# Will this change to a Trainium2 kernel pass its check?

The kernel runs 3 model parts in a row (fastc, vitl, phimoe) on the 8 cores of one Trainium2 chip. It is written with Tile and Bass and kept as a source tree under src/, which a build step joins into one file. The check builds it, runs it in the instruction-level simulator with the race detector on, and compares the outputs with a reference. The source before the change passes.

## The change

~~~diff
--- a/src/common/memory.py
+++ b/src/common/memory.py
@@ -80,6 +80,7 @@
     "vl_c": (2048, "enter", "enter"),
     "vl_rinv": (209536, "enter", "vattend"),
     "vl_up2": (12288, "enter", "enter"),
+    "ph_gb_rows": (27648, "enter", "keys"),
     "vl_b_up": (12544, "enter", "mlp"),
     "vl_PT0": (2048, "vattend", "vattend"),
     "vl_PT1": (6144, "vattend", "vattend"),
@@ -88,6 +89,8 @@
     "vl_xr": (24576, "enter", "project"),
     "vl_b_down": (35840, "vattend", "project"),
     "ph_cols": (210752, "keys", "pattend"),
+    "ph_gb": (210784, "keys", "pattend"),
+    "ph_own_rows": (211904, "keys", "leave"),
     "ident32": (210944, "keys", "pattend"),
     "ph_mask": (211456, "keys", "pattend"),
     "ph_tiles16": (211520, "keys", "keys"),
@@ -113,6 +116,7 @@
     "ph_last_hid": (60928, "mlp", "mlp"),
     "ph_share": (12800, "mlp", "pattend"),
     "ph_shares": (22528, "mlp", "pattend"),
+    "ph_y1T": (12288, "pattend", "leave"),
     "vl_y10": (10240, "pattend", "leave"),
     "ph_xT": (15680, "pattend", "pattend"),
     "ph_c": (15936, "pattend", "pattend"),
@@ -122,7 +126,6 @@
     "ph_cn": (16768, "pattend", "pattend"),
     "ph_scaled": (17280, "pattend", "pattend"),
     "ph_hT": (18304, "pattend", "pattend"),
-    "ph_res": (18816, "pattend", "leave"),
     "ph_raw": (18944, "pattend", "pattend"),
     "ph_qk": (19104, "pattend", "pattend"),
     "ph_vT": (19264, "pattend", "pattend"),
--- a/src/phimoe/attend.py
+++ b/src/phimoe/attend.py
@@ -65,7 +65,7 @@
         made = mix(m, h, own, Pn, v_new)
         done.at(m.pe.now(), m.const.ident, h.shares, h.avg, h.ones, h.diag, h.xT, h.sq, h.hT, h.wq, h.wk, h.wv, h.rot, h.raw, h.qk, h.keys, h.sT, h.ident32,
                 h.Pn, h.vT, h.v_new, h.PT, h.PT_new, h.values, m.arena.pairs[3])
-        done.at(made, h.xT, h.c, h.sq, h.res, h.root, h.diag, h.ident32, h.cn, h.cols.cols, h.scaled, h.hT, h.raw, h.qk, h.sT, h.s_new, h.mask, h.stats,
+        done.at(made, h.xT, h.c, h.sq, h.y1T, h.root, h.diag, h.ident32, h.cn, h.gb, h.scaled, h.hT, h.raw, h.qk, h.sT, h.s_new, h.mask, h.stats,
                 h.P, h.Pn, h.PT, h.PT_new, h.mix, m.arena.pairs[3])
         done.act = [h.vT, h.v_new, h.P, h.s_new, h.stats, m.const.half, m.arena.pairs[3]]
         done.pool = [h.root, m.const.half]
--- a/src/phimoe/leave.py
+++ b/src/phimoe/leave.py
@@ -11,13 +11,13 @@
     nc, pe, act = m.nc, m.pe, m.act
     ps = m.arena.bank(6)[0:ROWS, 0:256]
     with section(m, "ph_leave") as done:
-        for j in range(2):
-            nc.tensor.matmul(ps[:, 128 * j : 128 * j + 128], lhsT=h.res[:, j, :], rhs=m.const.ident[:, :], start=j == 0, stop=False)
+        for k in range(8):
+            nc.tensor.matmul(ps[:, k:256:8], lhsT=h.y1T[:, k, :], rhs=h.own_rows[:, :], start=k == 0, stop=False)
         for k in range(16):
             t = nc.tensor.matmul(ps, lhsT=h.mixT[:, k, :], rhs=h.wo[:, k, :], start=False, stop=k == 15)
         act.wait(pe.did(t))
         act.did(nc.scalar.copy(out=h.y2[:, :], in_=ps))
-        done.pe = [h.res, h.mixT, h.wo, m.const.ident, m.arena.pairs[3]]
+        done.pe = [h.y1T, h.own_rows, h.mixT, h.wo, m.arena.pairs[3]]
         done.act = [h.y2, m.arena.pairs[3]]
 def mix_to_all(h):
     return to_all(h.mix_all[:, :, :], h.mix[:, :], "R p f -> S p R f")
--- a/src/phimoe/prepare.py
+++ b/src/phimoe/prepare.py
@@ -12,13 +12,19 @@
         dve.did(g.memset(h.ones[:, :], 1.0))
         for j in range(4):
             self.tiles = dve.did(g.tensor_copy(out=h.tiles16[:, j, :], in_=c.ident[0:OWN, 0:OWN]))
+        dve.did(g.tensor_copy(out=h.own_rows[:, :], in_=c.ident[:, m.ds((m.pid_dve & 3) * 32, 32)]))
+        ps = m.arena.bank16(4)[:, 64:96].rearrange("p (k r) -> p k r", r=4)
+        for k in range(8):
+            last = nc.tensor.transpose(ps[:, k, :], h.gb_rows[:, k:1024:8], c.ident[0:4, 0:4])
+        dve.wait(m.pe.did(last))
+        self.gb = dve.did(g.tensor_copy(out=h.gb[:, :, :], in_=ps))
         dve.wait(h.cols.turn(m, 5))
         dve.wait(dve.did(g.tensor_scalar(h.rot[:, :], c.ident[:, :], cos, None, ALU.mult)))
         dve.did(g.tensor_scalar(h.rot[0:64, 64:128], c.ident[0:64, 0:64], sin[0:64, :], None, ALU.mult))
         dve.did(g.tensor_scalar(h.rot[64:128, 0:64], c.minus[64:128, 64:128], sin[64:128, :], None, ALU.mult))
     def mask(self, m, h):
         nc, pe, dve, ps = m.nc, m.pe, m.dve, m.arena.bank(4)[0:64, 0:OWN]
-        pe.wait(self.tiles)
+        pe.wait(self.tiles, self.gb)
         dve.wait(pe.did(nc.tensor.matmul(ps, lhsT=h.tiles16[:, :, :].rearrange("b h c -> b (h c)"), rhs=m.const.ident[0:OWN, 0:OWN], start=True, stop=True)))
         dve.did(nc.vector.tensor_scalar(h.mask[:, :], ps, 1.0, 1e30, ALU.subtract, ALU.mult))
 def turn_keys(m, h, blocks):
@@ -36,7 +42,7 @@
 def prepare(m, h):
     with section(m, "ph_prepare") as done:
         Constants(m, h).mask(m, h)
-        done.pe = [h.cols.rows, h.tiles16, m.const.ident, m.arena.pairs[2]]
-        done.dve = [h.ones, h.cols.cols, h.mask, h.rot, h.tiles16, m.const.ident, m.const.minus, m.arena.pairs[2]]
+        done.pe = [h.cols.rows, h.gb_rows, h.tiles16, m.const.ident, m.arena.pairs[2]]
+        done.dve = [h.ones, h.gb, h.own_rows, h.cols.cols, h.mask, h.rot, h.tiles16, m.const.ident, m.const.minus, m.arena.pairs[2]]
         done.pool = [h.ident32, h.avg, h.root, m.const.ident]
 
--- a/src/phimoe/rows.py
+++ b/src/phimoe/rows.py
@@ -21,7 +21,7 @@
     by_row = lambda x: x.unsqueeze(1).to_broadcast(one)
     dve.wait(dve.did(nc.vector.tensor_tensor(h.c[:, :, :], h.xT[:, :, :], by_row(mean), ALU.subtract)))
     squares = dve.did(nc.vector.tensor_tensor(h.sq[:, :, :], h.c[:, :, :], h.c[:, :, :], ALU.mult))
-    dve.did(nc.vector.tensor_copy(out=h.res[:, :, :], in_=y1[:, m.ds((m.pid_dve & 3) * 2, 2), :]))
+    dve.did(nc.vector.tensor_copy(out=h.y1T[:, :, :], in_=y1))
     own.up(2)
     var = m.arena.bank(7)[0:OWN, 32:33]
     pe.wait(squares)
@@ -37,7 +37,7 @@
     pe.wait(diag)
     dve.wait(pe.did(nc.tensor.matmul(roots, lhsT=h.ones[:, :], rhs=h.diag[:, :], start=True, stop=True)))
     dve.wait(dve.did(nc.vector.tensor_tensor(h.cn[:, :, :], h.c[:, :, :], by_row(roots), ALU.mult)))
-    gain, bias = (h.cols.cols[:, 16 * j : 16 * j + 16].rearrange("p (c k) -> p c k", c=2).unsqueeze(3).to_broadcast(wide) for j in range(2))
+    gain, bias = (h.gb[:, :, 2 * j : 2 * j + 2].rearrange("p k c -> p c k").unsqueeze(3).to_broadcast(wide) for j in range(2))
     dve.wait(dve.did(nc.vector.tensor_tensor(h.scaled[:, :, :, :], h.cn[:, :, :].unsqueeze(1).to_broadcast(wide), gain, ALU.mult)))
     t = dve.did(nc.vector.tensor_tensor(h.hT[:, :, :, :], h.scaled[:, :, :, :], bias, ALU.add))
     own.down(42)
--- a/src/phimoe/state.py
+++ b/src/phimoe/state.py
@@ -7,7 +7,9 @@
 class Phimoe:
     def __init__(self, m, stream):
         at, i = m.arena.at, m.ins
-        self.cols = Columns(m, "ph", [(k, i["phimoe_" + k]) for k in ("g_a", "b_a")], spare=2)
+        self.cols = Columns(m, "ph", [], spare=2)
+        self.gb_rows, self.gb = at("ph_gb_rows", [4, 1024], BF16), at("ph_gb", [128, 8, 4], F32)
+        self.own_rows = at("ph_own_rows", [128, 32], BF16)
         self.ident32 = at("ident32", [128, 128], F32)
         self.mask = at("ph_mask", [64, OWN], F32)
         self.tiles16 = at("ph_tiles16", [OWN, 4, OWN], BF16)
@@ -30,7 +32,7 @@
         self.diag = at("ph_diag", [OWN, OWN], F32)
         self.ones = at("ph_ones", [OWN, 128], F32)
         self.cn = at("ph_cn", [128, 8, OWN], F32)
-        self.res = at("ph_res", [128, 2, ROWS], BF16)
+        self.y1T = at("ph_y1T", [128, 8, ROWS], BF16)
         self.scaled = at("ph_scaled", [128, 2, 8, OWN], F32)
         self.hT = at("ph_hT", [128, 2, 8, OWN], BF16)
         self.raw = at("ph_raw", [128, 5, OWN], BF16)
@@ -49,13 +51,20 @@
         self.mixT = at("ph_mixT", [128, 16, ROWS], BF16)
         self.y2 = at("ph_y2", [ROWS, 256], BF16)
         self.y2_all = at("ph_y2_all", [ROWS, 2048], BF16)
-        self.wq = stream.add_at("ph_wq", 16, RING_AT + 7 * SLOT, i["phimoe_w_q"])
-        self.wk, self.wv, self.wo = (stream.add_at("ph_w" + c, s, RING_AT + b, i["phimoe_w_" + c], "kv") for c, s, b in (("k", 17, 0), ("v", 17, 4096), ("o", 18, 8192)))
+        self.wq, self.wk, self.wv = (self.weight(m, stream, k, s, b, i["phimoe_w_" + k]) for k, s, b in (("q", 16, 7 * SLOT), ("k", 17, 0), ("v", 17, 4096)))
+        self.wo = stream.add_at("ph_wo", 18, RING_AT + 8192, i["phimoe_w_o"])
+    @staticmethod
+    def weight(m, stream, k, slot, inner, src):
+        t = m.arena.on("ph_w" + k, [128, 16, src.shape[1]], BF16, RING_AT + inner)
+        stream.load("ph_w" + k, slot, t, [(t[:, :, :].rearrange("p (c k) n -> p c (k n)", c=2), src.rearrange("(c p k) n -> p c (k n)", p=128, k=8))], "q" if k == "q" else "kv")
+        return t
     def load_small(self, batch, m):
         q, i, r = m.nc.sync, m.ins, self.cols.n - 2
         table = m.nc.inline_tensor(m.np.array([[r == 7] for r in range(8)], dtype="float32"), name="ph_last_core")
         batch.load(q, self.flag, (self.flag[:, :], table[m.ds(m.pid, 1), :].to_broadcast([128, 1])))
         self.cols.load(batch, q, [(self.cols.rows[r + j : r + j + 1, c : c + 64], i[k]) for j, k in enumerate(("phimoe_cos", "phimoe_sin")) for c in (0, 64)])
+    def load_late(self, batch, q, ins):
+        batch.load(q, self.gb_rows, *[(self.gb_rows[2 * j : 2 * j + 2, :], ins["phimoe_" + k].rearrange("(c n) -> c n", c=2)) for j, k in enumerate(("g_a", "b_a"))])
     def load(self, m, done):
         for t, k in ((self.keys, "phimoe_k_past"), (self.values, "phimoe_v_past")):
             batch = Batch(m, done, k)
--- a/src/schedule.py
+++ b/src/schedule.py
@@ -57,7 +57,7 @@
     with opened(m, outs, 2, "aside") as cc:
         cc.point_to_point(m, plan, outs)
     stream.start(7, 13, 14)
-    v.load_late(m)
+    v.load_late(m, h)
     with opened(m, [v.mix_got[:, :, :]], 1) as cc:
         vl_attend.attend(m, v)
         cc.send(vl_attend.to_owners(v))
--- a/src/vitl/last.py
+++ b/src/vitl/last.py
@@ -17,7 +17,7 @@
         done.at(pe.now(), h.last_got, v.up[0])
         x = m.arena.bank(7)[:, 0:256]
         for k in range(8):
-            last = nc.tensor.transpose(x[:, ROWS * k : ROWS * k + ROWS], v.xb[rows, 128 * k : 128 * k + 128], h.ident32[rows, rows])
+            last = nc.tensor.transpose(x[:, ROWS * k : ROWS * k + ROWS], v.xb[rows, k:1024:8], h.ident32[rows, rows])
         dve.wait(pe.did(last))
         kept = dve.did(nc.vector.tensor_scalar(h.last_x[:, :], x, h.flag[:, 0:1], None, ALU.mult))
         own.up(1)
@@ -25,7 +25,7 @@
         share = m.arena.bank(6)[:, 128:384]
         for k in range(8):
             for j in range(4):
-                last = nc.tensor.matmul(share[:, ROWS * k : ROWS * k + ROWS], lhsT=v.down[0][:, j, 128 * k : 128 * k + 128], rhs=h.last_hid[:, j, :], start=j == 0, stop=j == 3)
+                last = nc.tensor.matmul(share[:, ROWS * k : ROWS * k + ROWS], lhsT=v.down[0][:, j, k:1024:8], rhs=h.last_hid[:, j, :], start=j == 0, stop=j == 3)
         dve.wait(pe.did(last), kept)
         made = dve.did(nc.vector.scalar_tensor_tensor(h.share[:, :], share, 1 / SLOPE, h.last_x[:, :], ALU.mult, ALU.add))
         done.at(pe.now(), v.xb, h.ident32, v.down[0], h.last_hid, m.arena.pairs[3])
--- a/src/vitl/state.py
+++ b/src/vitl/state.py
@@ -53,11 +53,12 @@
         rows = lambda k, h: ins[f"vitl_{k}_a"][512 * h : 512 * h + 512].rearrange("(p k) -> p k", k=4)
         batch.load(q, self.gb16, *[(self.gb16[:, j, 4 * h : 4 * h + 4], rows(k, h)) for j, k in enumerate("gb") for h in range(2)])
         batch.load(q, self.bv, (self.bv[:, :], ins["vitl_b_v"].unsqueeze(0)))
-    def load_late(self, m):
+    def load_late(self, m, h):
         q, i = m.nc.sync, m.ins
         with section(m, "vl_load_late") as done:
             batch = Batch(m, done, "late")
             batch.load(q, self.b_o, (self.b_o[0:1, :], i["vitl_b_o"].unsqueeze(0)))
             batch.load(q, self.b_down, (self.b_down[:, :], i["vitl_b_down"].unsqueeze(0).to_broadcast([128, 1024])))
+            h.load_late(batch, q, i)
             batch.end()
 
~~~

## Review

The change moves the phimoe gain and bias to ph_gb_rows and ph_gb, replaces ph_res by ph_y1T and ph_own_rows, and permutes the feature order. Which later tiles lie at 27648, 210784, 211904 and 12288 during their stages, and how does src/common/memory.py check overlaps?

~~~text
$ cat -n src/common/memory.py | sed -n '80,159p'
80	    "vl_c": (2048, "enter", "enter"),
81	    "vl_rinv": (209536, "enter", "vattend"),
82	    "vl_up2": (12288, "enter", "enter"),
83	    "vl_b_up": (12544, "enter", "mlp"),
84	    "vl_PT0": (2048, "vattend", "vattend"),
85	    "vl_PT1": (6144, "vattend", "vattend"),
86	    "vl_mix_send": (18432, "vattend", "project"),
87	    "vl_mix_got": (20480, "vattend", "mlp"),
88	    "vl_xr": (24576, "enter", "project"),
89	    "vl_b_down": (35840, "vattend", "project"),
90	    "ph_cols": (210752, "keys", "pattend"),
91	    "ident32": (210944, "keys", "pattend"),
92	    "ph_mask": (211456, "keys", "pattend"),
93	    "ph_tiles16": (211520, "keys", "keys"),
94	    "ph_rot": (211648, "keys", "pattend"),
95	    "ph_avg": (14912, "keys", "pattend"),
96	    "ph_ones": (15168, "keys", "pattend"),
97	    "vl_mixT": (22528, "project", "project"),
98	    "vl_xb": (31744, "project", "leave"),
99	    "vl_n_stats": (37888, "project", "project"),
100	    "vl_n_mv": (27648, "project", "project"),
101	    "vl_n_rstd": (27680, "project", "project"),
102	    "vl_shift": (27712, "project", "project"),
103	    "vl_n_xn0": (38016, "project", "project"),
104	    "vl_hT": (40096, "project", "pattend"),
105	    "ph_last_send": (59392, "project", "mlp"),
106	    "vl_down3": (43008, "keys", "leave"),
107	    "ph_last_got": (28672, "project", "mlp"),
108	    "vl_hid0": (2048, "mlp", "leave"),
109	    "vl_hid1": (4096, "mlp", "leave"),
110	    "vl_hid2": (6144, "mlp", "leave"),
111	    "vl_hid3": (8192, "mlp", "leave"),
112	    "ph_last_x": (59904, "mlp", "mlp"),
113	    "ph_last_hid": (60928, "mlp", "mlp"),
114	    "ph_share": (12800, "mlp", "pattend"),
115	    "ph_shares": (22528, "mlp", "pattend"),
116	    "vl_y10": (10240, "pattend", "leave"),
117	    "ph_xT": (15680, "pattend", "pattend"),
118	    "ph_c": (15936, "pattend", "pattend"),
119	    "ph_sq": (16448, "pattend", "pattend"),
120	    "ph_diag": (16704, "pattend", "pattend"),
121	    "ph_root": (13312, "keys", "pattend"),
122	    "ph_cn": (16768, "pattend", "pattend"),
123	    "ph_scaled": (17280, "pattend", "pattend"),
124	    "ph_hT": (18304, "pattend", "pattend"),
125	    "ph_res": (18816, "pattend", "leave"),
126	    "ph_raw": (18944, "pattend", "pattend"),
127	    "ph_qk": (19104, "pattend", "pattend"),
128	    "ph_vT": (19264, "pattend", "pattend"),
129	    "ph_v_new": (19296, "pattend", "pattend"),
130	    "ph_sT": (19552, "pattend", "pattend"),
131	    "ph_s_new": (20064, "pattend", "pattend"),
132	    "ph_P": (20128, "pattend", "pattend"),
133	    "ph_Pn": (21216, "pattend", "pattend"),
134	    "ph_PT": (21760, "pattend", "pattend"),
135	    "ph_PT_new": (22016, "pattend", "pattend"),
136	    "ph_stats": (22144, "pattend", "pattend"),
137	    "ph_mix": (22176, "pattend", "leave"),
138	    "ph_mix_all": (26624, "pattend", "leave"),
139	    "vl_y11": (10752, "pattend", "leave"),
140	    "vl_y12": (11264, "leave", "leave"),
141	    "vl_y13": (11776, "leave", "leave"),
142	    "vl_y14": (12032, "leave", "leave"),
143	    "ph_mixT": (13376, "leave", "leave"),
144	    "ph_y2": (14400, "leave", "leave"),
145	    "ph_y2_all": (27648, "leave", "leave"),
146	}
147	def verify(sizes):
148	    index = STAGES.index
149	    spans = [(name, at, at + sizes[name], index(held[i]), index(held[i + 1])) for name, (at, *held) in PLAN.items() for i in range(0, len(held), 2)]
150	    for i, (name, lo, hi, first, last) in enumerate(spans):
151	        assert hi <= RING_AT or lo >= FIXED_AT + SLOT and hi <= SLAB, name
152	        for other, lo2, hi2, first2, last2 in spans[i + 1 :]:
153	            apart = hi <= lo2 or hi2 <= lo or last < first2 or last2 < first
154	            assert apart, f"{name} and {other} want the same bytes at the same time"
~~~

The diff and the listing together put ph_y1T at 12288 before ph_share at 12800, ph_gb between ph_cols at 210752 and ident32 at 210944, and ph_own_rows after ph_rot. The overlap check is by bytes and stages. The lines so far leave the helper definitions unseen. Where are the stream methods load and add_at, Batch and the section helper defined in src?

~~~text
$ grep -rnE '^ *(class|def) ' src/common
src/common/warm.py:1:def idle_matmul(m, out):
src/common/warm.py:4:def stay_warm(m, n, free=None, bank=0):
src/common/warm.py:8:def keep_warm(m, n, bank=0):
src/common/arena.py:4:class Arena:
src/common/arena.py:5:    def __init__(self, nc):
src/common/arena.py:10:    def at(self, name, shape, dtype):
src/common/arena.py:16:    def on(self, name, shape, dtype, offset):
src/common/arena.py:19:    def check(self):
src/common/arena.py:22:    def bank(self, i):
src/common/arena.py:24:    def bank16(self, i):
src/common/engines.py:2:class Line:
src/common/engines.py:3:    def __init__(self, sem, engine):
src/common/engines.py:5:    def did(self, ins):
src/common/engines.py:9:    def wait(self, *ticks):
src/common/engines.py:17:    def now(self):
src/common/engines.py:19:class Done:
src/common/engines.py:20:    def __init__(self):
src/common/engines.py:22:    def at(self, tick, *tensors):
src/common/engines.py:26:def section(m, name):
src/common/engines.py:40:def whole(t):
src/common/engines.py:42:class Banks:
src/common/engines.py:43:    def __init__(self, m, banks):
src/common/engines.py:45:    def take(self):
src/common/engines.py:50:    def give(self, b, tick):
src/common/stream.py:4:def hold(m, tensors):
src/common/stream.py:7:class Batch:
src/common/stream.py:8:    def __init__(self, m, done, name):
src/common/stream.py:10:    def load(self, queue, tensor, *moves):
src/common/stream.py:15:    def end(self):
src/common/stream.py:17:class Stream:
src/common/stream.py:18:    def __init__(self, m):
src/common/stream.py:20:    def add(self, name, slot, inner, src, group=None):
src/common/stream.py:24:    def place(self, name, slot, inner, k, n):
src/common/stream.py:26:    def add_at(self, name, slot, offset, src, group=None):
src/common/stream.py:30:    def load(self, name, slot, tensor, moves, group=None):
src/common/stream.py:32:    def start(self, *slots, behind=()):
src/common/stream.py:37:    def emit(self, done, *slots, first=None):
src/common/stream.py:52:    def sem(self, slot, group):
src/common/machine.py:7:class Machine:
src/common/machine.py:8:    def __init__(self, tc, ins, outs):
(89 lines in all)
~~~

wo keeps add_at but without a group named "kv" in the changed text, and wq moves to group "q". The grep placed Stream in src/common/stream.py. How does the stream key its semaphores by slot and group, and does dropping "kv" for wo alter a wait?

~~~text
$ cat -n src/common/stream.py | sed -n '1,60p'
1	from src.common.engines import section, whole
2	from src.common.memory import RING, RING_AT, SLOT
3	from src.common.names import BF16
4	def hold(m, tensors):
5	    if tensors:
6	        m.nc.sync.keepalive_nop([m.nc.sync.lower_ap(whole(t)) for t in tensors])
7	class Batch:
8	    def __init__(self, m, done, name):
9	        self.done, self.sem, self.count, self.tensors = done, m.tc.alloc_semaphore("in_" + name), 0, []
10	    def load(self, queue, tensor, *moves):
11	        for out, src in moves:
12	            queue.dma_start(out=out, in_=src).then_inc(self.sem, 16)
13	        self.count += 16 * len(moves)
14	        self.tensors.append(tensor)
15	    def end(self):
16	        self.done.more[(self.sem, self.count)] = self.tensors
17	class Stream:
18	    def __init__(self, m):
19	        self.m, self.loads, self.sems = m, {}, {}
20	    def add(self, name, slot, inner, src, group=None):
21	        t = self.place(name, slot, inner, src.shape[0] // 128, src.shape[1])
22	        self.load(name, slot, t, [(t[:, :, :], src.rearrange("(k p) n -> p k n", p=128))], group)
23	        return t
24	    def place(self, name, slot, inner, k, n):
25	        return self.m.arena.on(name, [128, k, n], BF16, RING_AT + (slot % RING) * SLOT + inner)
26	    def add_at(self, name, slot, offset, src, group=None):
27	        t = self.m.arena.on(name, [128, src.shape[0] // 128, src.shape[1]], BF16, offset)
28	        self.load(name, slot, t, [(t[:, :, :], src.rearrange("(k p) n -> p k n", p=128))], group)
29	        return t
30	    def load(self, name, slot, tensor, moves, group=None):
31	        self.loads.setdefault(slot, []).append((group or name, tensor, moves))
32	    def start(self, *slots, behind=()):
33	        with section(self.m, "load") as done:
34	            hold(self.m, behind)
35	            self.emit(done, *slots)
36	            next(iter(done.more.values())).extend(behind)
37	    def emit(self, done, *slots, first=None):
38	        for s in slots:
39	            groups = {}
40	            for group, tensor, moves in self.loads.pop(s):
41	                groups.setdefault(group, []).append((tensor, moves))
42	            for n, (group, loads) in enumerate(groups.items()):
43	                if first is not None and n >= first:
44	                    self.loads.setdefault(s, []).extend((group, *load) for load in loads)
45	                    continue
46	                sem, count = self.sem(s, group), 0
47	                for tensor, moves in loads:
48	                    for out, src in moves:
49	                        self.m.nc.sync.dma_start(out=out, in_=src).then_inc(sem, 16)
50	                        count += 16
51	                done.more[(sem, count)] = [tensor for tensor, _ in loads]
52	    def sem(self, slot, group):
53	        place, groups = slot % RING, self.sems.setdefault(slot % RING, {})
54	        names = groups.setdefault(slot, [])
55	        if group not in names:
56	            names.append(group)
57	        n = names.index(group)
58	        if (place, n) not in self.sems:
59	            self.sems[place, n] = self.m.tc.alloc_semaphore(f"in_{place}_{n}")
60	        return self.sems[place, n]
~~~

The group names serve as an index per slot, so wo under its own name in slot 18 still takes index 0 if it stands alone there; wk and wv keep "kv". In which order do the sections of the kernel run, and where do prepare, load_late and the keys stage stand?

~~~text
$ cat -n src/schedule.py | sed -n '1,80p'
1	from src.common.exchange import in_written_order, on_core_0, opened
2	from src.common.names import BF16, SP
3	from src.common.stream import Stream
4	from src.fastc import attend as fc_attend
5	from src.fastc.conv import conv
6	from src.fastc.config import EPS
7	from src.fastc.ffn import ffn, then_norm
8	from src.fastc.final import rows_plan, second_group, store_rows, then_out, to_next, turn_out
9	from src.fastc.qkv import queries_keys, to_heads, values, values_to_heads
10	from src.fastc.start import Meanwhile, load_small, other_diagonals, start
11	from src.fastc.state import Fastc
12	from src.phimoe import attend as ph_attend
13	from src.phimoe.leave import collect, leave, mix_to_all, y2_of_all
14	from src.phimoe.prepare import prepare, turn_keys
15	from src.phimoe.rows import shares_to_all
16	from src.phimoe.state import Phimoe
17	from src.vitl import attend as vl_attend
18	from src.vitl.config import PIECES
19	from src.vitl.enter import enter
20	from src.vitl.fold import Fold, fold_bias_now
21	from src.vitl.last import last_mlp
22	from src.vitl.mlp import Own, rest
23	from src.vitl.project import last_to_all, project, turn_bias
24	from src.vitl.state import Vitl
25	def fastc(m, f, v, h, stream):
26	    start(m, f, stream)
27	    ffn(m, f, f.xin, "f1", f.f1up, f.f1down, Meanwhile(m, f), then_norm(m, f, EPS), 3)
28	    with opened(m, [f.qT[0:64, :], f.kT[0:64, :]], 2) as cc:
29	        queries_keys(m, f)
30	        cc.send(*to_heads(f))
31	    with opened(m, [f.V[:, :, 0:64]], 3, "values") as cc:
32	        values(m, f)
33	        cc.send(*values_to_heads(f))
34	    other_diagonals(m, f)
35	    stream.start(3, 4, 5, 6, behind=(f.kT, f.V))
36	    with opened(m, [f.mix_got[0:84, :, :]], 1) as cc:
37	        fc_attend.attend(m, f)
38	        cc.send(fc_attend.to_owners(f))
39	    stream.start(8, 9, behind=(f.mix_got,))
40	    load_small(m, f, v, h)
41	    with opened(m, [c[:, :, :, :] for c in v.c_all], 2) as cc:
42	        conv(m, f)
43	        stream.start(10, 11)
44	        ffn(m, f, f.x, "f2", f.f2up, f.f2down, Fold(m, v), then_out(m, f), 5)
45	        turn_out(m, f, 0)
46	        cc.send(to_next(f, v, 0))
47	        second_group(m, f)
48	        fold_bias_now(m, v)
49	        turn_keys(m, h, (0, 1))
50	        turn_out(m, f, 1)
51	        cc.send(to_next(f, v, 1))
52	def vitl(m, f, v, h, stream, y0_all):
53	    turn_bias(m, v)
54	    enter(m, v)
55	    stream.start(12, behind=v.c_all)
56	    plan, outs = rows_plan(f, v, y0_all)
57	    with opened(m, outs, 2, "aside") as cc:
58	        cc.point_to_point(m, plan, outs)
59	    stream.start(7, 13, 14)
60	    v.load_late(m)
61	    with opened(m, [v.mix_got[:, :, :]], 1) as cc:
62	        vl_attend.attend(m, v)
63	        cc.send(vl_attend.to_owners(v))
64	    store_rows(m, f, y0_all)
65	    prepare(m, h)
66	    turn_keys(m, h, (2, 3))
67	    stream.start(15, behind=(v.mix_got,))
68	    own = Own(m, v)
69	    with opened(m, [h.last_got[:, :, :]], 1, "last") as cc:
70	        project(m, v, h)
71	        last_to_all(m, h, cc)
72	    with opened(m, [h.shares[:, :, :]], 1) as cc:
73	        last_mlp(m, v, h, own)
74	        cc.send(shares_to_all(h))
75	    stream.start(16, 17, 18, behind=(h.shares,))
76	    return own
77	def phimoe(m, v, h, own):
78	    store = m.nc.sync.dma_start
79	    rows = m.outs[1][:, :].rearrange("(r p) f -> p r f", p=128)
80	    def y1_out(i):
~~~

Slots 16 to 18 start together at src/schedule.py line 75; load_late at line 60 precedes prepare at line 65. How does section in src/common/engines.py turn the done lists into waits between sections?

~~~text
$ cat -n src/common/engines.py | sed -n '1,60p'
1	from contextlib import contextmanager
2	class Line:
3	    def __init__(self, sem, engine):
4	        self.engine, self.sem, self.n, self.seen = engine, sem, 0, {}
5	    def did(self, ins):
6	        ins.then_inc(self.sem, 1)
7	        self.n += 1
8	        return self, self.n
9	    def wait(self, *ticks):
10	        for tick in ticks:
11	            if tick is None:
12	                continue
13	            line, n = tick
14	            if self.seen.get(line, 0) < n:
15	                self.engine.wait_ge(line.sem, n)
16	                self.seen[line] = n
17	    def now(self):
18	        return self, self.n
19	class Done:
20	    def __init__(self):
21	        self.pe, self.act, self.dve, self.pool, self.more = [], [], [], [], {}
22	    def at(self, tick, *tensors):
23	        line, n = tick
24	        self.more.setdefault((line.sem, n), []).extend(tensors)
25	@contextmanager
26	def section(m, name):
27	    lines = {"pe": m.pe, "act": m.act, "dve": m.dve, "pool": m.pool}
28	    for line in lines.values():
29	        line.n, line.seen = 0, {}
30	    done, table = Done(), {}
31	    with m.tc.tile_critical(name=name, done=table):
32	        yield done
33	        for key, line in lines.items():
34	            tensors = getattr(done, key)
35	            assert line.n > 0 or not tensors, (name, key)
36	            if line.n:
37	                table.setdefault((line.sem, line.n), []).extend(whole(t) for t in tensors)
38	        for key, tensors in done.more.items():
39	            table.setdefault(key, []).extend(whole(t) for t in tensors)
40	def whole(t):
41	    return t[(slice(None),) * len(t.shape)]
42	class Banks:
43	    def __init__(self, m, banks):
44	        self.m, self.banks, self.turn, self.free = m, banks, 0, {}
45	    def take(self):
46	        b = self.banks[self.turn % len(self.banks)]
47	        self.turn += 1
48	        self.m.pe.wait(self.free.get(b))
49	        return b
50	    def give(self, b, tick):
51	        self.free[b] = tick
~~~

Each section resets its engine lines and hands Tile a table from a semaphore count to whole tensors. The remaining risks are tiles at 12544 and the rest of the y1 readers. Where are b_up, y1_all, res, share and last_got used over src?

~~~text
$ grep -rnE 'pid_dve|b_up\b|y1_all|h\.res\b|h\.share\b|h\.shares|cols\(|last_got|up2\b|h\.cols|ph_cols|h\.wq|h\.wk|h\.wv' src
src/vitl/last.py:13:                last = nc.tensor.matmul(ps[j], lhsT=v.up[0][:, k, 128 * j : 128 * j + 128], rhs=h.last_got[:, k, :], start=k == 0, stop=k == 7)
src/vitl/last.py:16:            hid = act.did(nc.scalar.activation(out=h.last_hid[:, j, :], in_=ps[j], func=ACT.Silu, scale=SLOPE, bias=v.b_up[:, j : j + 1]))
src/vitl/last.py:17:        done.at(pe.now(), h.last_got, v.up[0])
src/vitl/last.py:30:        made = dve.did(nc.vector.scalar_tensor_tensor(h.share[:, :], share, 1 / SLOPE, h.last_x[:, :], ALU.mult, ALU.add))
src/vitl/last.py:32:        done.at(hid, h.last_hid, v.b_up, m.arena.pairs[3])
src/vitl/last.py:33:        done.at(made, h.last_x, h.flag, h.share, m.arena.pairs[3])
src/vitl/mlp.py:25:            self.made[t] = m.act.did(nc.scalar.activation(out=v.hid[t // 8][:, t % 8, :], in_=ps, func=ACT.Silu, scale=SLOPE, bias=v.b_up[:, t : t + 1]))
src/vitl/mlp.py:28:            self.use(self.made[t], v.hid[t // 8], v.b_up, m.arena.pairs[b // 2])
src/vitl/project.py:9:    nc, dve, b = m.nc, m.dve, v.cols.at["b_up"]
src/vitl/project.py:12:        dve.wait(dve.did(nc.vector.tensor_scalar(v.up2[:, :, :], both, SLOPE, None, ALU.mult)))
src/vitl/project.py:13:        pid, twice = m.pid_dve, v.up2[:, :, :].rearrange("p a t -> p (a t)")
src/vitl/project.py:15:            dve.did(nc.vector.tensor_copy(out=v.b_up[:, t : t + n], in_=twice[:, m.ds(u * 4, n)]))
src/vitl/project.py:16:        done.dve = [v.cols.cols, v.up2, v.b_up]
src/vitl/project.py:44:        ticks = turner.scaled(v.hT, 8, lambda k: v.cols("g_m", k), lambda k: v.cols("b_m", k))
src/vitl/project.py:56:    cc.from_core(m, 7, h.last_got[:, :, :], h.last_send[:, :, :])
src/vitl/state.py:11:        keys = ["g_m", "b_m", "b_up", "b_q", "b_k"]
src/vitl/state.py:49:        self.up2 = at("vl_up2", [128, 2, 32], F32)
src/vitl/state.py:50:        self.b_up = at("vl_b_up", [128, 32], F32)
src/schedule.py:69:    with opened(m, [h.last_got[:, :, :]], 1, "last") as cc:
src/schedule.py:72:    with opened(m, [h.shares[:, :, :]], 1) as cc:
src/schedule.py:75:    stream.start(16, 17, 18, behind=(h.shares,))
src/schedule.py:83:        store(out=rows[:, 1:8, cols], in_=h.y1_all[i][:, 1:8, :])
src/schedule.py:84:    y1 = [(h.y1_all[i][:, :, :], v.y1[i][:, :]) for i in range(len(PIECES))]
src/common/machine.py:14:        self.pid, self.pid_dve = self.nc.sync.partition_id(), self.nc.vector.partition_id()
src/common/memory.py:82:    "vl_up2": (12288, "enter", "enter"),
src/common/memory.py:83:    "vl_b_up": (12544, "enter", "mlp"),
src/common/memory.py:90:    "ph_cols": (210752, "keys", "pattend"),
src/common/memory.py:107:    "ph_last_got": (28672, "project", "mlp"),
src/phimoe/rows.py:5:    return to_all(h.shares[:, :, :], h.share[:, :], "R p f -> S p R f")
src/phimoe/rows.py:8:    half, wide, one = m.pid_dve & 1, [128, 2, 8, OWN], [128, 8, OWN]
src/phimoe/rows.py:11:        last = nc.tensor.matmul(y1, lhsT=m.const.ident[:, :], rhs=h.shares[:, r, :], start=r == 0, stop=r == 7)
src/phimoe/rows.py:24:    dve.did(nc.vector.tensor_copy(out=h.res[:, :, :], in_=y1[:, m.ds((m.pid_dve & 3) * 2, 2), :]))
src/phimoe/rows.py:40:    gain, bias = (h.cols.cols[:, 16 * j : 16 * j + 16].rearrange("p (c k) -> p c k", c=2).unsqueeze(3).to_broadcast(wide) for j in range(2))
src/phimoe/state.py:19:        self.last_got = at("ph_last_got", [128, 8, ROWS], BF16)
src/phimoe/state.py:24:        self.y1_all = [m.arena.on(f"ph_y1_all{i}", [128, 8, width], BF16, RING_AT + 2 * SLOT + 16 * first)
src/phimoe/leave.py:15:            nc.tensor.matmul(ps[:, 128 * j : 128 * j + 128], lhsT=h.res[:, j, :], rhs=m.const.ident[:, :], start=j == 0, stop=False)
src/phimoe/leave.py:20:        done.pe = [h.res, h.mixT, h.wo, m.const.ident, m.arena.pairs[3]]
src/phimoe/prepare.py:7:        g, r = nc.vector, h.cols.n - 2
src/phimoe/prepare.py:8:        cos, sin = h.cols.cols[:, r : r + 1], h.cols.cols[:, r + 1 : r + 2]
src/phimoe/prepare.py:15:        dve.wait(h.cols.turn(m, 5))
(53 lines in all)
~~~

The grep shows 40 of its 53 lines, so not all users; rows.py is a changed reader of y1 and of gain and bias. What is y1 in rows.py, which dtype and order does it hold, and how do xT and res derive from it?

~~~text
$ cat -n src/phimoe/rows.py | sed -n '1,60p'
1	from src.common.exchange import to_all
2	from src.common.names import ALU
3	from src.phimoe.config import EPS, OWN, ROWS
4	def shares_to_all(h):
5	    return to_all(h.shares[:, :, :], h.share[:, :], "R p f -> S p R f")
6	def rows(m, h, own):
7	    nc, pe, dve, pool = m.nc, m.pe, m.dve, m.pool
8	    half, wide, one = m.pid_dve & 1, [128, 2, 8, OWN], [128, 8, OWN]
9	    y1 = m.arena.bank(6)[:, 0:256]
10	    for r in range(8):
11	        last = nc.tensor.matmul(y1, lhsT=m.const.ident[:, :], rhs=h.shares[:, r, :], start=r == 0, stop=r == 7)
12	    y1 = y1.rearrange("p (k t) -> p k t", t=ROWS)
13	    dve.wait(pe.did(last))
14	    t = dve.did(nc.vector.tensor_copy(out=h.xT[:, :, :], in_=y1[:, :, m.ds(half * OWN, OWN)]))
15	    own.up(1)
16	    mean = m.arena.bank(7)[:, 0:OWN]
17	    pe.wait(t)
18	    for k in range(8):
19	        last = nc.tensor.matmul(mean, lhsT=h.avg[:, :], rhs=h.xT[:, k, :], start=k == 0, stop=k == 7)
20	    dve.wait(pe.did(last))
21	    by_row = lambda x: x.unsqueeze(1).to_broadcast(one)
22	    dve.wait(dve.did(nc.vector.tensor_tensor(h.c[:, :, :], h.xT[:, :, :], by_row(mean), ALU.subtract)))
23	    squares = dve.did(nc.vector.tensor_tensor(h.sq[:, :, :], h.c[:, :, :], h.c[:, :, :], ALU.mult))
24	    dve.did(nc.vector.tensor_copy(out=h.res[:, :, :], in_=y1[:, m.ds((m.pid_dve & 3) * 2, 2), :]))
25	    own.up(2)
26	    var = m.arena.bank(7)[0:OWN, 32:33]
27	    pe.wait(squares)
28	    for k in range(8):
29	        last = nc.tensor.matmul(var, lhsT=h.sq[:, k, :], rhs=h.avg[:, 0:1], start=k == 0, stop=k == 7)
30	    dve.wait(pe.did(last))
31	    pool.wait(dve.did(nc.vector.tensor_scalar(h.root[0:OWN, 0:1], var, EPS, None, ALU.add)))
32	    dve.wait(pool.did(nc.gpsimd.tensor_tensor(h.root[:, 1:2], h.root[:, 0:1], m.const.half[:, 0:1], ALU.pow)))
33	    diag = dve.did(nc.vector.tensor_scalar(h.diag[:, :], h.ident32[0:OWN, 0:OWN], h.root[0:OWN, 1:2], None, ALU.mult))
34	    own.up(1)
35	    own.down(6)
36	    roots = m.arena.bank(7)[:, 64 : 64 + OWN]
37	    pe.wait(diag)
38	    dve.wait(pe.did(nc.tensor.matmul(roots, lhsT=h.ones[:, :], rhs=h.diag[:, :], start=True, stop=True)))
39	    dve.wait(dve.did(nc.vector.tensor_tensor(h.cn[:, :, :], h.c[:, :, :], by_row(roots), ALU.mult)))
40	    gain, bias = (h.cols.cols[:, 16 * j : 16 * j + 16].rearrange("p (c k) -> p c k", c=2).unsqueeze(3).to_broadcast(wide) for j in range(2))
41	    dve.wait(dve.did(nc.vector.tensor_tensor(h.scaled[:, :, :, :], h.cn[:, :, :].unsqueeze(1).to_broadcast(wide), gain, ALU.mult)))
42	    t = dve.did(nc.vector.tensor_tensor(h.hT[:, :, :, :], h.scaled[:, :, :, :], bias, ALU.add))
43	    own.down(42)
44	    return t
~~~

In attend.py, what ordering and done entries stand around xT, y1T, gb, wq, wk and wv?

~~~text
$ cat -n src/phimoe/attend.py | sed -n '1,75p'
1	from src.common.engines import section
2	from src.common.names import ACT, ALU, AXIS_X
3	from src.phimoe.config import OWN, SCALE
4	from src.phimoe.qkv import qkv
5	from src.phimoe.rows import rows
6	def scores(m, h, own, qk, v_new):
7	    nc, pe, dve = m.nc, m.pe, m.dve
8	    q = h.qk[:, 0:4, :]
9	    pe.wait(qk)
10	    ps = m.arena.bank(6)[0:64, 128 : 128 + OWN]
11	    new = pe.did(nc.tensor.matmul(ps, lhsT=q.rearrange("p h b -> p (h b)"), rhs=h.qk[:, 4, :], start=True, stop=True))
12	    pe.wait(v_new)
13	    by_key = m.arena.bank(7)[:, 128:256].rearrange("p (t h b) -> p t h b", t=2, b=OWN)
14	    for b in range(OWN):
15	        for t in range(2):
16	            last = nc.tensor.matmul(by_key[:, t, :, b], lhsT=h.keys[:, b, t, :], rhs=q[:, :, b], start=True, stop=True)
17	    dve.wait(new)
18	    s_new = dve.did(nc.vector.tensor_tensor(h.s_new[:, :], ps, h.mask[:, :], ALU.add))
19	    dve.wait(pe.did(last))
20	    sT = dve.did(nc.vector.tensor_copy(out=h.sT[:, :, :], in_=by_key.rearrange("p t h b -> p t (h b)")))
21	    own.down(4)
22	    pe.wait(sT)
23	    for t in range(2):
24	        last = nc.tensor.transpose(m.arena.bank(6)[0:64, 256 + t * 128 : 384 + t * 128], h.sT[:, t, :], h.ident32[:, :])
25	    return pe.did(last), s_new
26	def softmax(m, h, rows, s_new):
27	    nc, act, dve, st = m.nc, m.act, m.dve, h.stats
28	    past = m.arena.bank(6)[0:64, 256:512]
29	    dve.wait(s_new)
30	    dve.did(nc.vector.tensor_reduce(out=st[:, 1:2], in_=h.s_new[:, :], axis=AXIS_X, op=ALU.max))
31	    dve.wait(rows)
32	    dve.wait(dve.did(nc.vector.tensor_reduce(out=st[:, 0:1], in_=past, axis=AXIS_X, op=ALU.max)))
33	    act.wait(dve.did(nc.vector.tensor_scalar(st[:, 2:3], st[:, 0:1], st[:, 1:2], -SCALE, ALU.max, ALU.mult)))
34	    act.did(nc.scalar.activation(out=h.P[:, 0:256], in_=past, func=ACT.Exp, scale=SCALE, bias=st[:, 2:3], accum_out=st[:, 3:4]))
35	    t = act.did(nc.scalar.activation(out=h.P[:, 256:272], in_=h.s_new[:, :], func=ACT.Exp, scale=SCALE, bias=st[:, 2:3], accum_out=st[:, 4:5]))
36	    dve.wait(t)
37	    dve.wait(dve.did(nc.vector.tensor_tensor(st[:, 5:6], st[:, 3:4], st[:, 4:5], ALU.add)))
38	    dve.wait(dve.did(nc.vector.reciprocal(st[:, 6:7], st[:, 5:6])))
39	    return dve.did(nc.vector.tensor_scalar(h.Pn[:, :], h.P[:, :], st[:, 6:7], None, ALU.mult))
40	def mix(m, h, own, Pn, v_new):
41	    nc, pe, act, dve = m.nc, m.pe, m.act, m.dve
42	    ps = m.arena.bank16(7)[:, 512:704]
43	    pe.wait(Pn, v_new)
44	    for t in range(2):
45	        nc.tensor.transpose(ps[:, t * 64 : t * 64 + 64], h.Pn[:, t * 128 : t * 128 + 128], m.const.ident[0:64, 0:64])
46	    dve.wait(pe.did(nc.tensor.transpose(ps[0:OWN, 128:192], h.Pn[:, 256:272], m.const.ident[0:64, 0:64])))
47	    dve.did(nc.vector.tensor_copy(out=h.PT_new[:, :], in_=ps[0:OWN, 128:192]))
48	    t = dve.did(nc.vector.tensor_copy(out=h.PT[:, :, :].rearrange("p t c -> p (t c)"), in_=ps[:, 0:128]))
49	    own.down(4)
50	    out = m.arena.bank(6)[:, 0:64]
51	    cols, weights = out.rearrange("p (h b) -> p h b", b=OWN), h.PT[:, :, :].rearrange("p t (h b) -> p t h b", b=OWN)
52	    pe.wait(v_new, t)
53	    nc.tensor.matmul(out, lhsT=h.v_new[:, :], rhs=h.PT_new[:, :], start=True, stop=False)
54	    for b in range(OWN):
55	        for t in range(2):
56	            last = nc.tensor.matmul(cols[:, :, b], lhsT=h.values[:, b, t, :], rhs=weights[:, t, :, b], start=False, stop=b == OWN - 1 and t == 1)
57	    dve.wait(pe.did(last))
58	    return dve.did(nc.vector.tensor_copy(out=h.mix[:, :], in_=out))
59	def attend(m, h, own):
60	    with section(m, "ph_attend") as done:
61	        own.begin(done)
62	        qk, v_new = qkv(m, h, own, rows(m, h, own))
63	        Pn = softmax(m, h, *scores(m, h, own, qk, v_new))
64	        own.down(18)
65	        made = mix(m, h, own, Pn, v_new)
66	        done.at(m.pe.now(), m.const.ident, h.shares, h.avg, h.ones, h.diag, h.xT, h.sq, h.hT, h.wq, h.wk, h.wv, h.rot, h.raw, h.qk, h.keys, h.sT, h.ident32,
67	                h.Pn, h.vT, h.v_new, h.PT, h.PT_new, h.values, m.arena.pairs[3])
68	        done.at(made, h.xT, h.c, h.sq, h.res, h.root, h.diag, h.ident32, h.cn, h.cols.cols, h.scaled, h.hT, h.raw, h.qk, h.sT, h.s_new, h.mask, h.stats,
69	                h.P, h.Pn, h.PT, h.PT_new, h.mix, m.arena.pairs[3])
70	        done.act = [h.vT, h.v_new, h.P, h.s_new, h.stats, m.const.half, m.arena.pairs[3]]
71	        done.pool = [h.root, m.const.half]
72	        own.end()
~~~

The attend.py lines call qkv on the result of rows and name hT in the done entries. In last.py, which engines fill the share, and does every term of y1 (residual, bias, down product) take the new feature order 8p+k?

~~~text
$ cat -n src/vitl/last.py | sed -n '1,50p'
1	from src.common.engines import section
2	from src.common.names import ACT, ALU
3	from src.phimoe.config import LAST, ROWS
4	from src.vitl.config import SLOPE
5	def last_mlp(m, v, h, own):
6	    nc, pe, act, dve, rows = m.nc, m.pe, m.act, m.dve, slice(LAST, LAST + ROWS)
7	    with section(m, "vl_last") as done:
8	        own.begin(done)
9	        own.up(12)
10	        ps = [m.arena.bank(6)[:, ROWS * j : ROWS * j + ROWS] for j in range(4)]
11	        for j in range(4):
12	            for k in range(8):
13	                last = nc.tensor.matmul(ps[j], lhsT=v.up[0][:, k, 128 * j : 128 * j + 128], rhs=h.last_got[:, k, :], start=k == 0, stop=k == 7)
14	        act.wait(pe.did(last))
15	        for j in range(4):
16	            hid = act.did(nc.scalar.activation(out=h.last_hid[:, j, :], in_=ps[j], func=ACT.Silu, scale=SLOPE, bias=v.b_up[:, j : j + 1]))
17	        done.at(pe.now(), h.last_got, v.up[0])
18	        x = m.arena.bank(7)[:, 0:256]
19	        for k in range(8):
20	            last = nc.tensor.transpose(x[:, ROWS * k : ROWS * k + ROWS], v.xb[rows, 128 * k : 128 * k + 128], h.ident32[rows, rows])
21	        dve.wait(pe.did(last))
22	        kept = dve.did(nc.vector.tensor_scalar(h.last_x[:, :], x, h.flag[:, 0:1], None, ALU.mult))
23	        own.up(1)
24	        pe.wait(hid)
25	        share = m.arena.bank(6)[:, 128:384]
26	        for k in range(8):
27	            for j in range(4):
28	                last = nc.tensor.matmul(share[:, ROWS * k : ROWS * k + ROWS], lhsT=v.down[0][:, j, 128 * k : 128 * k + 128], rhs=h.last_hid[:, j, :], start=j == 0, stop=j == 3)
29	        dve.wait(pe.did(last), kept)
30	        made = dve.did(nc.vector.scalar_tensor_tensor(h.share[:, :], share, 1 / SLOPE, h.last_x[:, :], ALU.mult, ALU.add))
31	        done.at(pe.now(), v.xb, h.ident32, v.down[0], h.last_hid, m.arena.pairs[3])
32	        done.at(hid, h.last_hid, v.b_up, m.arena.pairs[3])
33	        done.at(made, h.last_x, h.flag, h.share, m.arena.pairs[3])
34	        own.up(15)
35	        own.end()
~~~

The diff shows the feature order 8p+k for share, gain and weights, where the last.py listing, from before the change, has slices of 128 * k, but rows.py line 25 and 34 call own.up after the y1T write at line 24, and mlp.py line 25 reads v.b_up, at 12544 to 12672, inside ph_y1T's 12288 to 12800. The hazards are that overlap, the gb_rows load and the ph_wo slot. Which up step reads b_up when?

~~~text
$ cat -n src/vitl/mlp.py | sed -n '1,75p'
1	from src.common.engines import Banks, section
2	from src.common.names import ACT, ALU
3	from src.common.norms import in_turn
4	from src.vitl.config import PIECES, SLOPE
5	class Own:
6	    def __init__(self, m, v):
7	        self.m, self.v, self.t, self.piece, self.k = m, v, 0, 0, 0
8	    def begin(self, done):
9	        self.done, self.banks, self.made, self.used = done, Banks(self.m, (0, 1, 2, 3)), {}, {}
10	    def end(self):
11	        for tick, tensor in self.used.values():
12	            self.done.at(tick, tensor)
13	    def use(self, tick, *tensors):
14	        for t in tensors:
15	            self.used[tick[0], id(t)] = tick, t
16	    def up(self, n):
17	        m, v, nc = self.m, self.v, self.m.nc
18	        for t in range(self.t, self.t + n):
19	            b, w = self.banks.take(), v.up[t // 8]
20	            ps = m.arena.bank(b)[:, 0:128]
21	            for i, k in enumerate(in_turn(8)):
22	                last = nc.tensor.matmul(ps, lhsT=w[:, k, t % 8 * 128 : t % 8 * 128 + 128], rhs=v.hT[:, k, :], start=i == 0, stop=i == 7)
23	            ready = m.pe.did(last)
24	            m.act.wait(ready)
25	            self.made[t] = m.act.did(nc.scalar.activation(out=v.hid[t // 8][:, t % 8, :], in_=ps, func=ACT.Silu, scale=SLOPE, bias=v.b_up[:, t : t + 1]))
26	            self.banks.give(b, self.made[t])
27	            self.use(ready, w, v.hT, m.arena.pairs[b // 2])
28	            self.use(self.made[t], v.hid[t // 8], v.b_up, m.arena.pairs[b // 2])
29	        self.t += n
30	    def down(self, n):
31	        m, v, nc = self.m, self.v, self.m.nc
32	        for i in range(n):
33	            (first, width, b), k = PIECES[self.piece], self.k
34	            ps, pair = m.arena.bank(b)[:, 0:width], m.arena.pairs[b // 2]
35	            m.pe.wait(self.made.get(k), None if k else self.banks.free.get(b))
36	            last = nc.tensor.matmul(ps, lhsT=v.hid[k // 8][:, k % 8, :], rhs=v.down[k // 8][:, k % 8, first : first + width], start=k == 0, stop=k == 31)
37	            self.k = (k + 1) % 32
38	            if k % 8 == 7 or i == n - 1:
39	                ready = m.pe.did(last)
40	                self.use(ready, v.hid[k // 8], v.down[k // 8], pair)
41	            if k == 31:
42	                m.dve.wait(ready)
43	                y1 = v.y1[self.piece]
44	                made = m.dve.did(nc.vector.scalar_tensor_tensor(y1[:, :], ps, 1 / SLOPE, v.xb[:, first : first + width], ALU.mult, ALU.add))
45	                self.use(made, y1, v.xb, pair)
46	                self.piece += 1
47	def rest(m, v, own, n):
48	    with section(m, "vl_rest") as done:
49	        own.begin(done)
50	        own.down(n)
51	        own.end()
~~~

How many up steps are taken in which section over the whole of src, and does any come after the y1T copy?

~~~text
$ grep -rnE '\.up\(|\.begin\(|Own\(|PIECES|ROWS =|OWN =|ROWS, |LAST =' src
src/vitl/config.py:3:OWN = 128
src/vitl/config.py:6:PIECES = ((0, 256, 4), (256, 256, 0), (512, 256, 2), (768, 128, 5), (896, 128, 4))
src/vitl/last.py:8:        own.begin(done)
src/vitl/last.py:9:        own.up(12)
src/vitl/last.py:23:        own.up(1)
src/vitl/last.py:34:        own.up(15)
src/vitl/mlp.py:4:from src.vitl.config import PIECES, SLOPE
src/vitl/mlp.py:33:            (first, width, b), k = PIECES[self.piece], self.k
src/vitl/mlp.py:49:        own.begin(done)
src/vitl/state.py:7:from src.vitl.config import PIECES
src/vitl/state.py:36:        self.y1 = [at(f"vl_y1{i}", [128, width], BF16) for i, (_, width, _) in enumerate(PIECES)]
src/schedule.py:18:from src.vitl.config import PIECES
src/schedule.py:68:    own = Own(m, v)
src/schedule.py:81:        cols = slice(PIECES[i][0], PIECES[i][0] + PIECES[i][1])
src/schedule.py:84:    y1 = [(h.y1_all[i][:, :, :], v.y1[i][:, :]) for i in range(len(PIECES))]
src/schedule.py:90:    with opened(m, [*(out for out, _ in y1[2:]), h.y2_all[:, :]], len(PIECES) - 1, "aside") as cc:
src/schedule.py:98:        for i in range(len(PIECES)):
src/phimoe/config.py:1:ROWS, WIDTH = 32, 2048
src/phimoe/config.py:2:OWN = 16
src/phimoe/config.py:3:LAST = 96
src/phimoe/rows.py:15:    own.up(1)
src/phimoe/rows.py:25:    own.up(2)
src/phimoe/rows.py:34:    own.up(1)
src/phimoe/state.py:6:from src.vitl.config import PIECES
src/phimoe/state.py:25:                       for i, (first, width, _) in enumerate(PIECES)]
src/phimoe/state.py:50:        self.y2 = at("ph_y2", [ROWS, 256], BF16)
src/phimoe/state.py:51:        self.y2_all = at("ph_y2_all", [ROWS, 2048], BF16)
src/phimoe/leave.py:12:    ps = m.arena.bank(6)[0:ROWS, 0:256]
src/phimoe/attend.py:61:        own.begin(done)
src/fastc/config.py:3:ROWS, GROUPS = 84, 2
src/fastc/config.py:5:OWN_ROWS = (slice(HALO, ROWS), slice(0, ROWS - HALO))
src/fastc/start.py:5:from src.fastc.config import EPS, GROUPS, HALO, OWN, ROWS, TAPS
src/fastc/start.py:42:            batch.load(q, t, (t[:, :], m.ins["fastc_" + k].unsqueeze(0).to_broadcast([ROWS, 512])))
src/fastc/start.py:67:        act.did(nc.scalar.activation(out=f.rinv[:, 0:1], in_=m.const.half[0:ROWS, 0:1], func=ACT.Silu))
src/fastc/state.py:4:from src.fastc.config import GROUPS, HALO, OWN, ROWS, TAPS, WINDOW
src/fastc/state.py:17:        self.bc = {k: at("fc_bc_" + k, [ROWS, 512], BF16) for k in ("g_out", "b_out")}
src/fastc/state.py:18:        self.x = at("fc_x", [ROWS, GROUPS, 512], F32)
src/fastc/state.py:19:        self.norm = Norm(m, "fc_n", ROWS, GROUPS, 512)
src/fastc/state.py:27:        self.xin = [at(f"fc_xin{g}", [ROWS, 512], BF16) for g in range(GROUPS)]
src/fastc/state.py:41:        self.rinv = at("fc_rinv", [ROWS, 4], F32)
(54 lines in all)
~~~

The lines decide the overlap: up steps 29 to 31 run in rows.py lines 25 and 34, after 12, 1, 15 and 1 steps, and read b_up at 12660 to 12672 inside ph_y1T. On the qkv side, do the projections still contract chunk c,k of hT with chunk 8c+k of wq, wk and wv, and do any waits or own.up calls there touch b_up?

~~~text
$ cat -n src/phimoe/qkv.py | sed -n '1,50p'
1	from src.common.names import ACT
2	from src.phimoe.config import OWN
3	def qkv(m, h, own, ready):
4	    nc, pe, act, dve = m.nc, m.pe, m.act, m.dve
5	    hT = h.hT[:, :, :, :].rearrange("p c k t -> p (c k) t")
6	    pe.wait(ready)
7	    raw_ps, v_ps, ready = m.arena.bank(6)[:, 256 : 256 + 5 * OWN], m.arena.bank(7)[:, 32 : 32 + OWN], []
8	    for j in range(6):
9	        w, c = (h.wq, j * 128) if j < 4 else ((h.wk, h.wv)[j - 4], 0)
10	        ps = raw_ps[:, j * OWN : (j + 1) * OWN] if j < 5 else v_ps
11	        for k in range(16):
12	            t = nc.tensor.matmul(ps, lhsT=w[:, k, c : c + 128], rhs=hT[:, k, :], start=k == 0, stop=k == 15)
13	        if j > 3:
14	            ready.append(pe.did(t))
15	    act.did(nc.scalar.activation(out=h.stats[:, 7:8], in_=m.const.half[0:64, 0:1], func=ACT.Exp))
16	    dve.wait(ready[0])
17	    raw = dve.did(nc.vector.tensor_copy(out=h.raw[:, :, :].rearrange("p h b -> p (h b)"), in_=raw_ps))
18	    act.wait(ready[1])
19	    vT = act.did(nc.scalar.copy(out=h.vT[:, :], in_=v_ps))
20	    own.down(6)
21	    turned = m.arena.bank(6)[:, 336 : 336 + 5 * OWN]
22	    pe.wait(raw)
23	    dve.wait(pe.did(nc.tensor.matmul(turned, lhsT=h.rot[:, :], rhs=h.raw[:, :, :], start=True, stop=True)))
24	    qk = dve.did(nc.vector.tensor_copy(out=h.qk[:, :, :].rearrange("p h b -> p (h b)"), in_=turned))
25	    pv = m.arena.bank16(7)[0:OWN, 128:256]
26	    pe.wait(vT)
27	    act.wait(pe.did(nc.tensor.transpose(pv, h.vT[:, :], m.const.ident[:, :])))
28	    v_new = act.did(nc.scalar.copy(out=h.v_new[:, :], in_=pv))
29	    own.down(4)
30	    return qk, v_new
~~~

The lines of qkv.py keep hT and weight chunks aligned and call only own.down. Remaining question: does the check report the unordered y1T write against the b_up reads as a race?

## Verdict

1. The change renumbers y1 features as 8p+k, loads gain and bias through ph_gb_rows, and keeps all of y1 in ph_y1T instead of a slice in ph_res.
2. Numbers: last.py, rows.py, the weights, gain and the leave residual all follow 8p+k; the sums agree on the lines read.
3. ph_gb_rows (27648 to 29696) is loaded in vl_load_late, listed in its batch, and read by PE in prepare, where Tile orders it; later aliases start in project or after it.
4. The group names of wq, wk, wv and wo still give the same slot indices in stream.py.
5. ph_y1T covers 12288 to 12800. vl_b_up covers 12544 to 12672; PLAN ends it at mlp, so verify accepts the pair. Yet Own.up takes 12+1+15 steps in vl_last, then 1+2+1 in rows.py lines 15, 25 and 34, so steps 28 to 31 read b_up on ACT inside ph_attend. Before, ph_res lay at 18816.
6. The DVE copy into ph_y1T waits for PE's mean, not for the ACT reads of b_up in ph_attend; ACT waits for PE's up products, not for the copy. A fresh Banks gives steps 28 to 31 four free banks, so PE does not link them.
7. The write and the reads are unordered: the race detector likely reports them.

Forecast: data race.

## The check

~~~text
tile_stack_fastc_vitl_phimoe.py: 39 modules, 2016 lines
E   concourse.bass_interp.WorkerRaceCondition: Worker process crashed during simulation: 1 (exit code 1), 2 (exit code 1), 3 (exit code 1), 4 (exit code 1), 5 (exit code 1), 6 (exit code 1), 7 (exit code 1), 8 (exit code 1)
E   Worker 1 raised bass_rust.RaceCondition: Single-core race (core 0)
E   WRITE(timed_kernel/ph_y1T_252) without proper synchronization with prior op READ(timed_kernel/vl_b_up_220) which is Activation instruction #229, but this WRITE is only synchronized with Activation instructions through #228.
E   Prior Instruction I-4619 : ACT Activation wait:S[did_pe]>=302 out=[dt.bfloat16@timed_kernel/vl_hid3_201_set+512:[[1024, 128], [1, 128]]] in=[dt.float32@banks01_set:[[1024, 128], [1, 128]], dt.float32@timed_kernel/vl_b_up_220_set+28:[[32, 128], [1, 1]], 1.702, 0] func=ActivationFunctionType.Silu  update:S[did_act]++1 layer=timed_kernel
E   Current Instruction I-4633 : DVE TensorCopy wait:S[did_pe]>=302 out=[dt.bfloat16@timed_kernel/ph_y1T_252_set:[[256, 128], [1, 256]]] in=[dt.float32@banks67_set:[[1024, 128], [1, 256]]]  update:S[did_dve]++1 layer=timed_kernel
E   Prior READ AP: PhysicalAccessPattern(ap=[[32, 128], [1, 1]], offset=28, dtype=dt.float32, dynamic_ap_info=None, memref='timed_kernel/vl_b_up_220', memsetref='timed_kernel/vl_b_up_220_set', shape_register=None, bass_ap=None)
E   Current WRITE AP: PhysicalAccessPattern(ap=[[256, 128], [1, 256]], offset=0, dtype=dt.bfloat16, dynamic_ap_info=None, memref='timed_kernel/ph_y1T_252', memsetref='timed_kernel/ph_y1T_252_set', shape_register=None, bass_ap=None)
E   Shadow view of prior READ:1961
E   Shadow view of current WRITE:1973
E   Prior Instruction Traceback:
E     File "test_sim_stack_fastc_vitl_phimoe.py", line 1161, in test_tile_stack_fastc_vitl_phimoe
E       _rtest()
E     File "test_sim_stack_fastc_vitl_phimoe.py", line 867, in test_tile_stack_fastc_vitl_phimoe
E       _ret = tile_stack_fastc_vitl_phimoe_kernel(tc, ins, outs)
E     File "src/main.py:12, in tile_stack_fastc_vitl_phimoe_kernel
E       schedule__run(common_machine__Machine(tc, ins, outs))
E     File "src/schedule.py:109, in schedule__run
E       schedule__phimoe(m, v, h, schedule__vitl(m, f, v, h, stream, y0_all))
E     File "src/schedule.py:86, in schedule__phimoe
E       phimoe_attend__attend(m, h, own)
E     File "src/phimoe/attend.py:62, in phimoe_attend__attend
E       qk, v_new = phimoe_qkv__qkv(m, h, own, phimoe_rows__rows(m, h, own))
E     File "src/phimoe/rows.py:15, in phimoe_rows__rows
E       own.up(1)
E     File "src/vitl/mlp.py:25, in up
E       self.made[t] = m.act.did(nc.scalar.activation(out=v.hid[t // 8][:, t % 8, :], in_=ps, func=common_names__ACT.Silu, scale=vitl_config__SLOPE, bias=v.b_up[:, t : t + 1]))
E   Current Instruction Traceback:
E     File "test_sim_stack_fastc_vitl_phimoe.py", line 1161, in test_tile_stack_fastc_vitl_phimoe
E       _rtest()
E     File "test_sim_stack_fastc_vitl_phimoe.py", line 867, in test_tile_stack_fastc_vitl_phimoe
E       _ret = tile_stack_fastc_vitl_phimoe_kernel(tc, ins, outs)
E     File "src/main.py:12, in tile_stack_fastc_vitl_phimoe_kernel
E       schedule__run(common_machine__Machine(tc, ins, outs))
E     File "src/schedule.py:109, in schedule__run
E       schedule__phimoe(m, v, h, schedule__vitl(m, f, v, h, stream, y0_all))
E     File "src/schedule.py:86, in schedule__phimoe
E       phimoe_attend__attend(m, h, own)
E     File "src/phimoe/attend.py:62, in phimoe_attend__attend
E       qk, v_new = phimoe_qkv__qkv(m, h, own, phimoe_rows__rows(m, h, own))
E     File "src/phimoe/rows.py:24, in phimoe_rows__rows
E       dve.did(nc.vector.tensor_copy(out=h.y1T[:, :, :], in_=y1))
E   caused by RuntimeError: in instruction I-4633: OpDebugInfo(OpDebugInfoData { op_name: None, tensorizer_id: None, filename: Some("tile_stack_fastc_vitl_phimoe.py"), lineno: Some(1202), bass_funcname: Some("phimoe_rows__rows"), kernel_name: Some("test_tile_stack_fastc_vitl_phimoe:timed_kernel"), 
E   (The other workers' errors are in this exception's `raised`, and on stderr.)
1 failed
~~~

## Finding the cause

The check answered with a race: the y1T write met the unordered ACT read of b_up at column 28, rows.py line 15. A home for 512 bytes through leave is needed. Which sections read b_down at 35840 and xb at 31744, and what shapes have they?

~~~text
$ grep -rnE 'b_down|\bxb\b|last_send|n_stats|vl_n|h\.y1T' src
src/vitl/last.py:20:            last = nc.tensor.transpose(x[:, ROWS * k : ROWS * k + ROWS], v.xb[rows, k:1024:8], h.ident32[rows, rows])
src/vitl/last.py:31:        done.at(pe.now(), v.xb, h.ident32, v.down[0], h.last_hid, m.arena.pairs[3])
src/vitl/mlp.py:44:                made = m.dve.did(nc.vector.scalar_tensor_tensor(y1[:, :], ps, 1 / SLOPE, v.xb[:, first : first + width], ALU.mult, ALU.add))
src/vitl/mlp.py:45:                self.use(made, y1, v.xb, pair)
src/vitl/project.py:47:        sent = dve.did(nc.vector.tensor_copy(out=h.last_send[:, :, :], in_=v.hT[:, :, LAST : LAST + ROWS]))
src/vitl/project.py:48:        done.at(sent, h.last_send)
src/vitl/project.py:50:            dve.did(nc.vector.tensor_tensor(v.xb[:, cols], ps, v.b_down[:, cols], ALU.add))
src/vitl/project.py:53:        done.dve = [v.mixT, v.cols.cols, v.xb, v.b_down, v.shift, *s.own(), *s.xn, *m.arena.pairs[1:3]]
src/vitl/project.py:56:    cc.from_core(m, 7, h.last_got[:, :, :], h.last_send[:, :, :])
src/vitl/state.py:30:        self.b_down = at("vl_b_down", [128, 1024], BF16)
src/vitl/state.py:31:        self.xb = at("vl_xb", [128, 1024], F32)
src/vitl/state.py:32:        self.norm = Norm(m, "vl_n", 128, 1, 1024)
src/vitl/state.py:61:            batch.load(q, self.b_down, (self.b_down[:, :], i["vitl_b_down"].unsqueeze(0).to_broadcast([128, 1024])))
src/common/memory.py:20:    "fc_n_stats": (18048, "start", "out"),
src/common/memory.py:90:    "vl_b_down": (35840, "vattend", "project"),
src/common/memory.py:102:    "vl_n_stats": (37888, "project", "project"),
src/common/memory.py:103:    "vl_n_mv": (27648, "project", "project"),
src/common/memory.py:104:    "vl_n_rstd": (27680, "project", "project"),
src/common/memory.py:106:    "vl_n_xn0": (38016, "project", "project"),
src/common/memory.py:108:    "ph_last_send": (59392, "project", "mlp"),
src/common/norms.py:15:        self.last = m.dve.did(m.nc.vector.bn_stats(out=self.stats[self.p, g, c, :], in_=x))
src/phimoe/rows.py:24:    dve.did(nc.vector.tensor_copy(out=h.y1T[:, :, :], in_=y1))
src/phimoe/state.py:20:        self.last_send = at("ph_last_send", [128, 8, ROWS], BF16)
src/phimoe/leave.py:15:            nc.tensor.matmul(ps[:, k:256:8], lhsT=h.y1T[:, k, :], rhs=h.own_rows[:, :], start=k == 0, stop=False)
src/phimoe/leave.py:20:        done.pe = [h.y1T, h.own_rows, h.mixT, h.wo, m.arena.pairs[3]]
src/phimoe/attend.py:68:        done.at(made, h.xT, h.c, h.sq, h.y1T, h.root, h.diag, h.ident32, h.cn, h.gb, h.scaled, h.hT, h.raw, h.qk, h.sT, h.s_new, h.mask, h.stats,
~~~

The grep shows b_down read at project.py line 50 with 2048 bytes from 35840, and xb with 4096 bytes ending at 35840; in memory.py no tile planned for pattend or leave starts between 35840 and 36352. The question for this run: does a home at 35840 for ph_y1T end the race and keep the outputs right?

The message names the DVE copy into ph_y1T (rows.py line 24) and the earlier ACT read of vl_b_up at column 28, issued by own.up(1) at rows.py line 15 through mlp.py line 25. Both wait on did_pe 302, and nothing orders the copy behind that ACT read: the copy is synchronized only through ACT instruction #228, and the read is #229. The change placed ph_y1T at 12288, 512 bytes, across vl_b_up at 12544 to 12672. PLAN ended vl_b_up at mlp, although own.up steps 28 to 31 read it in ph_attend, so verify accepted the overlap. Steps 29 to 31 (lines 25 and 34) read b_up too, and nothing orders them with the copy, so a wait of the copy for the read of step 28 alone would leave those reads unordered.

~~~diff
--- a/src/common/memory.py
+++ b/src/common/memory.py
@@ -81,7 +81,7 @@
     "vl_rinv": (209536, "enter", "vattend"),
     "vl_up2": (12288, "enter", "enter"),
     "ph_gb_rows": (27648, "enter", "keys"),
-    "vl_b_up": (12544, "enter", "mlp"),
+    "vl_b_up": (12544, "enter", "pattend"),
     "vl_PT0": (2048, "vattend", "vattend"),
     "vl_PT1": (6144, "vattend", "vattend"),
     "vl_mix_send": (18432, "vattend", "project"),
@@ -116,7 +116,7 @@
     "ph_last_hid": (60928, "mlp", "mlp"),
     "ph_share": (12800, "mlp", "pattend"),
     "ph_shares": (22528, "mlp", "pattend"),
-    "ph_y1T": (12288, "pattend", "leave"),
+    "ph_y1T": (35840, "pattend", "leave"),
     "vl_y10": (10240, "pattend", "leave"),
     "ph_xT": (15680, "pattend", "pattend"),
     "ph_c": (15936, "pattend", "pattend"),
~~~

The build likely accepts the plan, the race between ph_y1T and vl_b_up should be gone, and the kernel likely passes, since the 8p+k order agrees in the lines read; the unchecked strided matrix operands are the remaining risk.

~~~text
tile_stack_fastc_vitl_phimoe.py: 39 modules, 2016 lines
Relative error of output 0 in the simulator: 3.701e-03
Relative error of output 1 in the simulator: 4.550e-03
Relative error of output 2 in the simulator: 5.669e-03
1 passed
~~~

The fix was run again with one part left out at a time (lines of the changed kernel):
- src/common/memory.py:84: not needed, the check passes without it.
- src/common/memory.py:119: needed, the last part left.

What is left of the fix, which passes:

~~~diff
--- a/src/common/memory.py
+++ b/src/common/memory.py
@@ -116,7 +116,7 @@
     "ph_last_hid": (60928, "mlp", "mlp"),
     "ph_share": (12800, "mlp", "pattend"),
     "ph_shares": (22528, "mlp", "pattend"),
-    "ph_y1T": (12288, "pattend", "leave"),
+    "ph_y1T": (35840, "pattend", "leave"),
     "vl_y10": (10240, "pattend", "leave"),
     "ph_xT": (15680, "pattend", "pattend"),
     "ph_c": (15936, "pattend", "pattend"),
~~~

## Why

In src/common/memory.py the change places ph_y1T at 12288, 512 bytes long, over vl_b_up at 12544, 128 bytes long. PLAN ends vl_b_up at mlp, so verify accepts the pair, yet own.up, called in src/phimoe/rows.py, still reads it on ACT inside ph_attend. Nothing orders the DVE copy into ph_y1T at rows.py line 24 behind the ACT read of column 28 from line 15; the check raised RaceCondition naming these two. Moving ph_y1T alone to 35840 passed, which isolates the placement as the cause.

With vl_b_up ending at mlp in PLAN although ph_attend still reads it, the check passed while no tile written in ph_attend shared its bytes, and raised a race when ph_y1T did.

Read before the verdict: src/common/memory.py:80-159, src/common/stream.py:1-60, src/schedule.py:1-80, src/common/engines.py:1-60, src/phimoe/rows.py:1-60, src/phimoe/attend.py:1-75, src/vitl/last.py:1-50, src/vitl/mlp.py:1-75, src/phimoe/qkv.py:1-50.
